# Will this change to a Trainium2 kernel pass its check?

The kernel runs 3 model parts in a row (bertb, ebf, cerebras) on the 8 cores of one Trainium2 chip. It is written with Tile and Bass and kept as a source tree under src/, which a build step joins into one file. The check builds it, runs it in the instruction-level simulator with the race detector on, and compares the outputs with a reference. The source before the change passes.

## The change

~~~diff
--- a/src/bertb/out.py
+++ b/src/bertb/out.py
@@ -1,8 +1,11 @@
 from src.bertb.config import D
+from src.common import order
 from src.common.types import BF16
 def rows(p, part):
     return p.nc.dram_tensor("y0_rows_" + part.name, [part.hi - part.lo, D], BF16)[:, :].rearrange("(r q) f -> q r f", q=part.rows)
-def send(p, r, part, rows):
+def send(p, r, part, rows, after=None):
     r.gather(p.get("y0." + part.name)[:])
+    if after is not None:
+        order.behind(p, r.cc.last_trigger, after)
     p.sp.dma_start(out=p.outs[0][part.lo : part.hi, :].rearrange("(r q) f -> q r f", q=part.rows), in_=rows)
 
--- a/src/cerebras/front.py
+++ b/src/cerebras/front.py
@@ -10,7 +10,7 @@
     y, z, own = p.get("y1.own"), p.new("cerebras.z_own"), p.new("cerebras.zT_own")
     norm.normal_rows(p, z, y, 96)
     evac(p, own[:], transpose_chunks(p, ring, z, 96, 6)[:])
-    r.gather(own[:].rearrange("p c t -> p (c t)"))
+    return r.gather(own[:].rearrange("p c t -> p (c t)"))
 def spread(p, cols):
     h, every = p.new("cerebras.h"), p.get("cerebras.zT")[:].rearrange("p r (c t) -> p r c t", t=96)
     for c in range(KC):
--- a/src/common/exchange.py
+++ b/src/common/exchange.py
@@ -10,16 +10,12 @@
     def close(self):
         self.block.__exit__(None, None, None)
     def gather(self, src, pattern="R p f -> S p R f"):
-        self._send(src, repeat=pattern)
+        return self._send(src, repeat=pattern)
     def all_to_all(self, src, pattern, **sizes):
-        self._send(src, rearrange=pattern, sizes=sizes or None)
+        return self._send(src, rearrange=pattern, sizes=sizes or None)
     def _send(self, src, **how):
         dst, sem = self.dsts[self.n], self.cc.sems[self.n]
         self.n += 1
         inc = self.cc.remote_dma_broadcast_einops(dst, src, remote_sem=sem, **how)
-        self.cc.wait_inc(sem, inc, acquire=[dst])
-def gather(p, dst, src, pattern="R p f -> S p R f", stream=None):
-    r = Round(p, [dst], stream).open()
-    r.gather(src, pattern)
-    r.close()
+        return self.cc.wait_inc(sem, inc, acquire=[dst])
 
--- a/src/common/linear.py
+++ b/src/common/linear.py
@@ -13,20 +13,15 @@
             p.pe.matmul(out[:, at : at + PARTS], lhsT=stationary, rhs=moving, start=False, stop=False, skip_group_check=True)
 def evac(p, out, x, bias=None, scale=None, engine=None, func=None):
     if func is not None:
-        p.act.activation(out, x, func, bias=bias if bias is not None else 0.0, scale=1.0)
-        return
+        return p.act.activation(out, x, func, bias=bias if bias is not None else 0.0, scale=1.0)
     engine = engine or p.evac_engine()
     if scale is not None:
-        p.dve.tensor_scalar(out=out, in0=x, scalar1=bias, scalar2=scale, op0=ALU.add, op1=ALU.mult)
-    elif engine == "dve":
+        return p.dve.tensor_scalar(out=out, in0=x, scalar1=bias, scalar2=scale, op0=ALU.add, op1=ALU.mult)
+    if engine == "dve":
         if bias is None:
-            p.dve.tensor_copy(out, x)
-        else:
-            p.dve.tensor_scalar(out=out, in0=x, scalar1=bias, scalar2=None, op0=ALU.add)
-    elif bias is None:
-        p.act.copy(out, x)
-    else:
-        p.act.activation(out, x, AF.Identity, bias=bias, scale=1.0)
+            return p.dve.tensor_copy(out, x)
+        return p.dve.tensor_scalar(out=out, in0=x, scalar1=bias, scalar2=None, op0=ALU.add)
+    return p.act.copy(out, x) if bias is None else p.act.activation(out, x, AF.Identity, bias=bias, scale=1.0)
 def transpose_chunks(p, ring, src, rows, chunks, parts=PARTS, lo=0):
     ps = ring.next([chunks, rows], BF16, parts)
     for c in range(chunks):
--- /dev/null
+++ b/src/common/order.py
@@ -0,0 +1,8 @@
+from concourse import mybir
+def behind(p, later, earlier):
+    info = mybir.DependencyInfo(mybir.DependencyClass.Sync, mybir.DependencyReason.DATA)
+    p.tc.add_manual_dep(later.ins, earlier.ins.name, info, reason="order")
+def queued(p, later, earlier):
+    info = mybir.DependencyInfo(mybir.DependencyClass.NoSync, mybir.DependencyReason.DATA)
+    p.tc.add_manual_dep(later.ins, earlier.ins.name, info, reason="order")
+
--- a/src/common/stream.py
+++ b/src/common/stream.py
@@ -1,3 +1,4 @@
+from src.common import order
 from src.common.arena import Buf
 from src.common.types import BF16, PARTS
 SLOT = 9216
@@ -7,7 +8,7 @@
         self.key, self.shape, self.source, self.parts = key, list(shape), source, parts
 class Stream:
     def __init__(self, p, loads):
-        self.p, self.loads, self.tiles, self.next = p, loads, {}, 0
+        self.p, self.loads, self.tiles, self.next, self.held, self.owed = p, loads, {}, 0, False, 0
         self.slot = {load.key: i % SLOTS for i, load in enumerate(loads)}
         assert len(self.slot) == len(loads)
     @staticmethod
@@ -16,7 +17,7 @@
     def start(self, n=SLOTS):
         for _ in range(n):
             self._issue()
-    def _issue(self):
+    def _issue(self, after=None):
         if self.next == len(self.loads):
             return
         load, p = self.loads[self.next], self.p
@@ -24,13 +25,25 @@
         self.next += 1
         tile = self.tiles[load.key] = p.arena.sbuf.tile([load.parts, *load.shape], BF16, name=load.key.replace(".", "_"), offset=at)
         for part, src in load.source(p):
-            p.sp.dma_start(out=tile[part], in_=src)
+            dma = p.sp.dma_start(out=tile[part], in_=src)
+            if after is not None:
+                order.behind(p, dma, after)
     def take(self, key):
         assert key in self.tiles, f"{key} is not under way yet"
         return self.tiles[key]
     def done(self, *keys):
         for _ in keys:
-            self._issue()
+            if self.held:
+                self.owed += 1
+            else:
+                self._issue()
+    def hold(self):
+        self.held = True
+    def resume(self, after=None):
+        self.held = False
+        for _ in range(self.owed):
+            self._issue(after)
+        self.owed = 0
 def rows_source(name, lo, n):
     def source(p):
         src = p.ins[name][lo * PARTS : (lo + n) * PARTS, :]
--- a/src/ebf/gate.py
+++ b/src/ebf/gate.py
@@ -30,7 +30,7 @@
             stream.done("in")
     padded(p, cols, ring, z)
     convolve(p, ring, gate)
-    project(p, cols, stream, ring)
+    return project(p, cols, stream, ring)
 def padded(p, cols, ring, z):
     u = p.new("ebf.u")
     for lo in range(0, FC, 6):
@@ -52,6 +52,7 @@
     for m in range(KC):
         ps = ring.next([NEAR])
         features(p, ps[:], lambda k: w[k // KC][:, k % KC, m * 128 : (m + 1) * 128], lambda k: gated[:, k, :], FC)
-        evac(p, pair[:, KC + m, :], ps[:], bias=cols.col(p, "b_out", m))
+        last = evac(p, pair[:, KC + m, :], ps[:], bias=cols.col(p, "b_out", m))
     stream.done("out0", "out1")
+    return last
 
--- a/src/ebf/kv.py
+++ b/src/ebf/kv.py
@@ -16,5 +16,5 @@
     rows(p, ps, [bank.term(p, "b_v", OWN)] + [(own(k), wv[:, k, :]) for k in range(KC)], D)
     stream.done("wk", "wv")
     evac(p, v_own[:], ps[:, :D])
-    r.gather(v_own[:])
+    return r.gather(v_own[:])
 
--- a/src/ebf/out.py
+++ b/src/ebf/out.py
@@ -1,8 +1,10 @@
+from src.common import order
 from src.common.types import BF16
 from src.ebf.config import D, OWN, TOKENS
 def rows(p):
     return p.nc.dram_tensor("y1_rows", [TOKENS, D], BF16)[:, :].rearrange("(r q) f -> q r f", q=OWN)
-def emit(p, r, rows):
+def emit(p, r, rows, after):
     r.gather(p.get("y1.own")[:])
+    order.behind(p, r.cc.last_trigger, after)
     p.sp.dma_start(out=p.outs[1].rearrange("(r q) f -> q r f", q=OWN), in_=rows)
 
--- a/src/schedule.py
+++ b/src/schedule.py
@@ -79,38 +79,42 @@
     cols.turn(p, 7)
     bertb_qkv.emit(p, cols, narrow)
     r = bertb_mix.open_round(p)
+    all_cols[1].turn(p, 7)
+    all_cols[2].turn(p, 7)
+    ebf_front.clear_queries(p)
+    ebf_front.diagonals(p, all_cols[1])
     bertb_attention.emit(p, cols, MAIN)
     bertb_mix.send(p, r, MAIN)
     bertb_attention.emit(p, cols, HEAD)
     bertb_mix.send(p, r, HEAD)
     r.close()
-    all_cols[1].turn(p, 7)
-    all_cols[2].turn(p, 7)
     bertb_qkv.spread_norm_rows(p, bank, narrow)
-    ebf_front.diagonals(p, all_cols[1])
-    ebf_front.clear_queries(p)
     bertb_mix.emit(p, cols, bank, stream, MAIN, wide, narrow)
-    bertb_ffn.emit(p, cols, bank, stream, MAIN, wide, narrow)
+    bertb_ffn.up(p, cols, stream, MAIN, narrow)
+    stream.hold()
+    bertb_ffn.down(p, bank, stream, MAIN, wide)
 def ebf(p, stream, cols, bank, narrow, wide):
     y0_rows = bertb_out.rows(p, MAIN)
     r = ebf_kv.open_round(p, y0_rows)
     ebf_front.own(p, r, cols, narrow)
-    ebf_kv.emit(p, r, cols, bank, stream, wide, narrow)
+    stream.resume(ebf_kv.emit(p, r, cols, bank, stream, wide, narrow))
     ebf_front.halo(p, cols)
     ebf_gate.queries(p, cols, stream, narrow)
-    ebf_gate.emit(p, cols, bank, stream, wide, narrow)
-    bertb_out.send(p, r, MAIN, y0_rows)
+    projected = ebf_gate.emit(p, cols, bank, stream, wide, narrow)
+    bertb_out.send(p, r, MAIN, y0_rows, projected)
     r.close()
     ebf_attention.emit(p, stream)
     ebf_merge.emit(p, cols, bank, stream, wide, narrow)
+    stream.hold()
     ebf_mlp.emit(p, cols, bank, stream, wide, narrow)
 def cerebras(p, stream, all_cols, banks, narrow, wide):
     cols, bank = all_cols[2], banks[2]
     cerebras_tables.consts(p)
     y1_rows, y0_rows = ebf_out.rows(p), bertb_out.rows(p, HEAD)
     r = cerebras_front.open_round(p, y1_rows, y0_rows)
-    cerebras_front.emit(p, r, narrow)
-    ebf_out.emit(p, r, y1_rows)
+    arrived = cerebras_front.emit(p, r, narrow)
+    stream.resume(arrived)
+    ebf_out.emit(p, r, y1_rows, arrived)
     bertb_mix.emit(p, all_cols[0], banks[0], stream, HEAD, wide, narrow, "h")
     cerebras_front.spread(p, cols)
     cerebras_front.residual(p, y1_rows)
~~~

## Review

Nothing has been printed yet beyond the change itself, which holds back weight loads, moves column turns earlier and adds manual dependencies. This call asks in which order src/schedule.py runs its stages, and where each hold and resume would fall among the loads.

~~~text
$ cat -n src/schedule.py | sed -n '1,80p'
1	from src.bertb import attention as bertb_attention
2	from src.bertb import ffn as bertb_ffn
3	from src.bertb import load as bertb_load
4	from src.bertb import mix as bertb_mix
5	from src.bertb import out as bertb_out
6	from src.bertb import plan as bertb_plan
7	from src.bertb import qkv as bertb_qkv
8	from src.bertb.config import HEAD, MAIN
9	from src.cerebras import attention as cerebras_attention
10	from src.cerebras import ffn as cerebras_ffn
11	from src.cerebras import front as cerebras_front
12	from src.cerebras import mix as cerebras_mix
13	from src.cerebras import out as cerebras_out
14	from src.cerebras import plan as cerebras_plan
15	from src.cerebras import qkv as cerebras_qkv
16	from src.cerebras import tables as cerebras_tables
17	from src.common import constants
18	from src.common.arena import Arena, BankRing, Buf
19	from src.common.program import Program
20	from src.common.stream import SLOTS, Stream
21	from src.common.types import BF16
22	from src.ebf import attention as ebf_attention
23	from src.ebf import front as ebf_front
24	from src.ebf import gate as ebf_gate
25	from src.ebf import kv as ebf_kv
26	from src.ebf import merge as ebf_merge
27	from src.ebf import mlp as ebf_mlp
28	from src.ebf import out as ebf_out
29	from src.ebf import plan as ebf_plan
30	STAGES = ["b.load", "b.qkv", "b.attn", "b.mix", "b.ffn", "e.front", "e.kv", "e.gate", "e.attn", "e.merge", "e.mlp"]
31	STAGES += ["c.front", "c.qkv", "c.attn", "c.mix", "c.ffn", "b.head", "c.out"]
32	def hand_over():
33	    return [
34	        Buf("y0.main", [768], BF16, "b.ffn", "e.merge", parts=96),
35	        Buf("y0.head", [768], BF16, "c.front", "b.head", parts=64),
36	        Buf("y1.own", [768], BF16, "e.mlp", "c.front", parts=96),
37	    ]
38	def all_loads():
39	    heads, wo, ffn = cerebras_plan.loads()
40	    again = bertb_plan.loads("h")
41	    return bertb_plan.loads() + ebf_plan.loads() + again[:2] + heads + again[2:6] + wo + again[6:] + ffn
42	def run(tc, ins, outs):
43	    cols = [bertb_plan.columns(), ebf_plan.columns(), cerebras_plan.columns()]
44	    banks = [bertb_plan.row_bank(), ebf_plan.row_bank(), cerebras_plan.row_bank()]
45	    bufs = constants.bufs(STAGES[0], STAGES[-1]) + Stream.bufs(STAGES[0], STAGES[-1]) + hand_over()
46	    bufs += bertb_plan.bufs() + ebf_plan.bufs() + cerebras_plan.bufs()
47	    for x in (*cols, *banks):
48	        bufs += x.bufs()
49	    arena = Arena(tc, STAGES, bufs)
50	    with tc.sbuf_pool(name="small", bufs=6) as small, tc.sbuf_pool(name="arena", bufs=1) as sbuf, tc.psum_pool(name="banks", bufs=1) as psum:
51	        arena.open(sbuf, psum)
52	        p = Program(tc, ins, outs, arena)
53	        p.small = small
54	        stream = Stream(p, all_loads())
55	        narrow, wide = BankRing(arena, [0, 1, 2, 3], "n"), BankRing(arena, [4, 6], "w")
56	        layers(p, stream, cols, banks, narrow, wide)
57	def layers(p, stream, cols, banks, narrow, wide):
58	    load(p, stream, cols, banks)
59	    bertb(p, stream, cols[0], banks[0], cols, narrow, wide)
60	    ebf(p, stream, cols[1], banks[1], narrow, wide)
61	    cerebras(p, stream, cols, banks, narrow, wide)
62	def load(p, stream, cols, banks):
63	    bertb_load.inputs(p)
64	    p.read_index()
65	    bertb_load.projections(p)
66	    constants.emit(p)
67	    cols[0].load(p, p.sp)
68	    constants.load_masks(p)
69	    bertb_qkv.clear(p)
70	    for b in banks:
71	        b.emit(p, p.pool)
72	    cols[1].load(p, p.pool)
73	    stream.start(4)
74	    cols[2].load(p, p.sp)
75	    bertb_load.residuals(p)
76	    stream.start(SLOTS - 4)
77	def bertb(p, stream, cols, bank, all_cols, narrow, wide):
78	    bertb_load.transpose(p, narrow)
79	    cols.turn(p, 7)
80	    bertb_qkv.emit(p, cols, narrow)
~~~

The order of stages up to bertb_qkv.emit is known from src/schedule.py lines 57 to 80. This call asks how src/common/arena.py places buffers over the listed stages, since the column turns, ebf_front.diagonals and ebf_front.clear_queries move to before the attention.

~~~text
$ cat -n src/common/arena.py | sed -n '1,80p'
1	from src.common.types import BANK, F32, PARTS, width
2	SBUF_BYTES = 192 * 1024 - 512
3	class Buf:
4	    def __init__(self, key, free, dtype, first, last, parts=PARTS, slots=1, at=None):
5	        self.key, self.free, self.dtype, self.parts, self.slots, self.at = key, list(free), dtype, parts, slots, at
6	        self.first, self.last = first, last
7	        size = width(dtype)
8	        for n in free:
9	            size *= n
10	        self.slot_bytes = -(-size // 32) * 32
11	        self.bytes = self.slot_bytes * slots
12	class Arena:
13	    def __init__(self, tc, stages, bufs):
14	        self.tc, self.order = tc, {name: i for i, name in enumerate(stages)}
15	        self.bufs, self.turn, self.live = {}, {}, {}
16	        for b in bufs:
17	            assert b.key not in self.bufs, b.key
18	            self.bufs[b.key] = b
19	        self._place()
20	    def _life(self, b):
21	        return self.order[b.first], self.order[b.last]
22	    def _place(self):
23	        placed = [b for b in self.bufs.values() if b.at is not None]
24	        todo = [b for b in self.bufs.values() if b.at is None]
25	        span = lambda b: self._life(b)[1] - self._life(b)[0] + 1
26	        for b in sorted(todo, key=lambda b: (-span(b) // 6, -b.bytes)):
27	            s, e = self._life(b)
28	            assert s <= e, b.key
29	            taken = sorted((o.at, o.at + o.bytes) for o in placed if self._life(o)[0] <= e and s <= self._life(o)[1])
30	            at = 0
31	            for lo, hi in taken:
32	                if at + b.bytes <= lo:
33	                    break
34	                at = max(at, hi)
35	            assert at + b.bytes <= SBUF_BYTES, f"no room for {b.key}: {at + b.bytes} of {SBUF_BYTES}\n{self.table()}"
36	            b.at = at
37	            placed.append(b)
38	    def table(self):
39	        rows = sorted((b for b in self.bufs.values() if b.at is not None), key=lambda b: (self._life(b)[0], b.at))
40	        return "\n".join(f"{b.key:24s} {b.at:7d} +{b.bytes:6d} {b.first}..{b.last}" for b in rows)
41	    def open(self, sbuf, psum):
42	        self.sbuf, self.psum = sbuf, psum
43	    def new(self, key):
44	        b = self.bufs[key]
45	        turn = self.turn[key] = (self.turn.get(key, -1) + 1) % b.slots
46	        name = key.replace(".", "_")
47	        t = self.sbuf.tile([b.parts, *b.free], b.dtype, name=f"{name}_{turn}", offset=b.at + turn * b.slot_bytes)
48	        self.live[key] = t
49	        return t
50	    def get(self, key):
51	        return self.live[key]
52	    def banks(self, bank, free, dtype=F32, parts=PARTS, name="ps"):
53	        size = width(dtype)
54	        for n in free:
55	            size *= n
56	        assert bank * BANK + size <= 8 * BANK, (name, bank, free)
57	        return self.psum.tile([parts, *free], dtype, name=f"{name}_b{bank}", offset=bank * BANK)
58	class BankRing:
59	    def __init__(self, arena, banks, name):
60	        self.arena, self.list, self.name, self.n = arena, list(banks), name, 0
61	    def next(self, free, dtype=F32, parts=PARTS):
62	        bank = self.list[self.n % len(self.list)]
63	        self.n += 1
64	        return self.arena.banks(bank, free, dtype, parts, f"{self.name}{len(free)}")
~~~

src/common/arena.py lines 22 to 37 place each buffer against the stages first..last it declares, and line 47 makes the tile at that fixed offset, so a write before the declared first stage can land in another buffer. This call asks what src/ebf/plan.py declares for the moved ebf tiles.

~~~text
$ cat -n src/ebf/plan.py | sed -n '1,80p'
1	import concourse.bass as bass
2	from src.common.arena import Buf
3	from src.common.columns import Columns, matrix, whole
4	from src.common.rowbank import RowBank
5	from src.common.stream import Load, cols_source, rows_source
6	from src.common.types import BF16, F32
7	from src.ebf.config import COLS, D, FC, FF, HALO, HEADS, KC, MERGE_TAPS, NEAR, OWN, SPAN, TAPS, TOKENS
8	def columns():
9	    cols = Columns("ebf", "b.load", "b.qkv", "e.mlp")
10	    cols.add("taps", TAPS * FC, matrix("ebf_taps"))
11	    cols.add("merge_taps", MERGE_TAPS * FC, matrix("ebf_merge_taps"))
12	    for name, chunks in (("g_a", KC), ("b_a", KC), ("g_g", KC), ("b_g", KC), ("b_q", KC), ("b_k", KC), ("b_o", KC),
13	                         ("b_in", 2 * FC), ("g_s", FC), ("b_s", FC), ("b_out", KC), ("g_m", KC), ("b_m", KC), ("b_mup", FC)):
14	        cols.add(name, chunks, whole("ebf_" + name))
15	    return cols
16	def row_bank():
17	    bank = RowBank("ebf.bias_rows", D, "b.load", "e.mlp")
18	    for name in ("b_v", "b_merge", "b_mdown"):
19	        bank.add(name, "ebf_" + name, 0, D)
20	    for i in range(2):
21	        bank.add(f"b_in{i}", "ebf_b_in", FF + i * D, D)
22	    return bank
23	def loads():
24	    out = [Load("ebf." + key, [KC, D], rows_source("ebf_w_" + key[1], 0, KC)) for key in ("wk", "wv", "wq")]
25	    out += [Load(f"ebf.in{i}", [KC, D], cols_source("ebf_w_in", i * D, D)) for i in (2, 3, 0, 1)]
26	    out += [Load(f"ebf.out{i}", [KC, D], rows_source("ebf_w_out", i * KC, KC)) for i in range(2)]
27	    out += [Load(f"ebf.pos{i}", [HEADS // 2, TOKENS], position_source(i), parts=COLS) for i in range(2)]
28	    out += [Load("ebf.wo", [KC, D], rows_source("ebf_w_o", 0, KC))]
29	    out += [Load(f"ebf.merge{i}", [KC, D], rows_source("ebf_w_merge", i * KC, KC)) for i in range(2)]
30	    out += [Load(f"ebf.mup{i}", [KC, D], cols_source("ebf_w_mup", i * D, D)) for i in range(2)]
31	    return out + [Load(f"ebf.mdown{i}", [KC, D], rows_source("ebf_w_mdown", i * KC, KC)) for i in range(2)]
32	def position_source(half):
33	    def source(p):
34	        src, n, pid = p.ins["ebf_pos_bias"][:, :], HEADS // 2, p.pid
35	        view = lambda step, rows: bass.AP(tensor=src.tensor, offset=half * n * SPAN, ap=[[step, rows], [SPAN, n], [1, SPAN - step * (rows - 1)]])
36	        not_first, is_last = (p.nc.s_assert_within(x >> 3, 0, 1) for x in (pid + 7, pid + 1))
37	        before = p.nc.s_assert_within(not_first + (7 - pid) * OWN + (TOKENS - 1 - 7 * OWN), 0, TOKENS - 1)
38	        after = p.nc.s_assert_within(is_last + (7 - pid) * OWN - 1, 0, TOKENS - 1)
39	        rows = lambda lo, hi: (slice(lo, hi), slice(None), slice(None))
40	        out = [(rows(HALO, HALO + OWN), view(1, OWN)[:, :, bass.ds((7 - pid) * OWN, TOKENS)])]
41	        out.append((rows(0, HALO), view(0, HALO)[:, :, bass.ds(after, TOKENS)]))
42	        return out + [(rows(HALO + OWN, COLS), view(0, HALO)[:, :, bass.ds(before, TOKENS)])]
43	    return source
44	def bufs():
45	    b = []
46	    def add(key, free, first, last, dtype=BF16, **kw):
47	        b.append(Buf("ebf." + key, free, dtype, first, last, **kw))
48	    add("diag", [TAPS * FC, 128], "b.mix", "e.gate")
49	    add("merge_diag", [MERGE_TAPS * FC, 128], "b.mix", "e.merge")
50	    add("z", [D], "e.front", "e.mlp", parts=OWN, slots=2)
51	    add("ends", [2, KC, HALO], "e.front", "e.front")
52	    add("edges", [8, 2 * KC * HALO], "e.front", "e.kv")
53	    add("pick", [2, KC * HALO, 8], "e.kv", "e.kv", F32)
54	    add("halo", [2, KC * HALO], "e.kv", "e.kv", F32)
55	    add("hA", [KC, COLS], "e.front", "e.gate")
56	    add("hG", [KC, COLS], "e.front", "e.gate")
57	    add("k_own", [KC, OWN], "e.kv", "e.kv")
58	    add("v_own", [D], "e.kv", "e.kv", parts=OWN)
59	    add("k_all", [8, KC * OWN], "e.front", "e.attn")
60	    add("v_all", [8, D], "e.front", "e.attn", parts=OWN)
61	    add("qE", [KC, COLS], "e.front", "e.attn")
62	    add("qO", [KC, COLS], "e.front", "e.attn")
63	    add("gate", [FC, COLS], "e.gate", "e.gate")
64	    add("both", [FF], "e.gate", "e.gate", parts=COLS)
65	    add("z_both", [FF], "e.gate", "e.gate", parts=COLS)
66	    add("u", [FC, COLS], "e.gate", "e.gate")
67	    add("gated", [FC, NEAR], "e.gate", "e.gate")
68	    add("pair", [FC, NEAR], "e.gate", "e.merge")
69	    add("s", [TOKENS], "e.attn", "e.attn", F32, parts=COLS, slots=2)
70	    add("p", [TOKENS], "e.attn", "e.attn", parts=COLS, slots=2)
71	    add("pT", [8, COLS], "e.attn", "e.attn", parts=OWN, slots=2)
72	    add("mix", [D], "e.attn", "e.merge", parts=COLS)
73	    add("mixT", [KC, COLS], "e.merge", "e.merge")
74	    add("merged", [FC, OWN], "e.merge", "e.merge")
75	    add("x3", [D], "e.merge", "e.mlp", F32, parts=OWN)
76	    add("hM", [KC, OWN], "e.mlp", "e.mlp")
77	    add("hid", [FC, OWN], "e.mlp", "e.mlp")
78	    return b
~~~

src/common/arena.py lines 43 to 49 showed that new() never checks the stage. This call asks what src/ebf/front.py clears and writes in clear_queries and diagonals, and on which engine.

~~~text
$ cat -n src/ebf/front.py | sed -n '1,70p'
1	from src.common import constants, norm
2	from src.common.linear import transpose_halves
3	from src.common.types import ALU, AX, CORES, PARTS
4	from src.ebf.config import COLS, D, FC, HALO, KC, MERGE_TAPS, OWN, TAPS
5	def own(p, r, cols, ring):
6	    hA, hG, z, ends = p.new("ebf.hA"), p.new("ebf.hG"), p.new("ebf.z"), p.new("ebf.ends")
7	    norm.normal_rows(p, z, p.get("y0.main"), OWN)
8	    zT = transpose_halves(p, ring, z, OWN, KC)
9	    for engine, c, x in zT:
10	        put = p.dve.tensor_copy if engine == "dve" else p.act.copy
11	        for side, lo in ((0, 0), (1, OWN - HALO)):
12	            put(ends[:, side, c, :], x[:, lo : lo + HALO])
13	    r.gather(ends[:].rearrange("p s c t -> p (s c t)"))
14	    spread(p, cols, zT, lambda h, c: h[:, c, HALO : HALO + OWN], hA, hG)
15	def halo(p, cols):
16	    edges, halo = p.get("ebf.edges")[:].rearrange("p r (s f) -> p s f r", s=2), p.new("ebf.halo")
17	    pick = p.new("ebf.pick")
18	    for side, column in ((0, constants.BEFORE), (1, constants.AFTER)):
19	        one = constants.mask(p, column, n=CORES).unsqueeze(1).to_broadcast([PARTS, KC * HALO, CORES])
20	        p.dve.tensor_tensor(out=pick[:, side], in0=edges[:, 1 - side], in1=one, op=ALU.mult)
21	        p.dve.tensor_reduce(out=halo[:, side, :], in_=pick[:, side], axis=AX.X, op=ALU.add)
22	    place = lambda h, c: h[:].rearrange("p c (g f) -> p c g f", f=HALO)[:, c, 0::25, :]
23	    zT = [("dve" if c < 3 else "act", c, halo[:].rearrange("p s (c f) -> p c s f", f=HALO)[:, c]) for c in range(KC)]
24	    spread(p, cols, zT, place, p.get("ebf.hA"), p.get("ebf.hG"))
25	def spread(p, cols, zT, place, hA, hG):
26	    for h, name in ((hA, "a"), (hG, "g")):
27	        for engine, c, x in zT:
28	            norm.affine(p, place(h, c), x, cols.col(p, "g_" + name, c), cols.col(p, "b_" + name, c), engine)
29	def diagonals(p, cols):
30	    for key, name, n in (("ebf.diag", "taps", TAPS * FC), ("ebf.merge_diag", "merge_taps", MERGE_TAPS * FC)):
31	        out = p.new(key)
32	        ident = p.get("ident")[:].unsqueeze(1).to_broadcast([PARTS, n, PARTS])
33	        taps = cols.cols(p, name, n).unsqueeze(2).to_broadcast([PARTS, n, PARTS])
34	        p.pool.tensor_tensor(out=out[:], in0=ident, in1=taps, op=ALU.mult)
35	def clear_queries(p):
36	    p.pool.memset(p.new("ebf.qE")[64:], 0.0)
37	    p.pool.memset(p.new("ebf.qO")[:64], 0.0)
~~~

src/ebf/plan.py lines 48, 49, 61 and 62 declare diag and merge_diag from b.mix and qE and qO from e.front, while the change writes them before the attention stage b.attn. Hazards open so far: bytes shared through src/common/arena.py placement, held loads, and queue order from the new dependencies. This call asks where src/bertb/plan.py places the buffers that are live during bertb's attention, with their first and last stages.

~~~text
$ cat -n src/bertb/plan.py | sed -n '1,80p'
1	import concourse.bass as bass
2	from src.bertb.config import D, FC, HEAD, KC, MAIN, QT, TOKENS
3	from src.common.arena import Buf
4	from src.common.columns import Columns, whole
5	from src.common.rowbank import RowBank
6	from src.common.stream import Load, cols_source, rows_source
7	from src.common.types import BF16, F32
8	def pair_row(name):
9	    def source(p):
10	        v = p.ins[name]
11	        own = v[bass.ds(p.pid * 64, 64)].rearrange("(c f) -> c f", c=1)
12	        shared = v[bass.ds(p.pair * 64 + 512, 64)].rearrange("(c f) -> c f", c=1)
13	        return [(slice(0, 64), own), (slice(64, 128), shared)]
14	    return source
15	def columns():
16	    cols = Columns("bertb", "b.load", "b.load", "b.head")
17	    for name in ("q", "k", "v"):
18	        cols.add(name, 1, pair_row(f"bertb_b_{name}"))
19	    cols.add("g_a", KC, whole("bertb_g_a"))
20	    cols.add("b_a", KC, whole("bertb_b_a"))
21	    cols.add("b_up", FC, whole("bertb_b_up"))
22	    return cols
23	def row_bank():
24	    bank = RowBank("bertb.bias_rows", D, "b.load", "b.head")
25	    for name in ("b_o", "b_down", "g_m", "b_m"):
26	        bank.add(name, "bertb_" + name, 0, D)
27	    return bank
28	def wo_source(half):
29	    def source(p):
30	        src, r0 = p.ins["bertb_w_o"], 4 * half
31	        out = [((slice(0, 64), slice(None), slice(None)), src[r0 * 64 : (r0 + 4) * 64, :].rearrange("(r d) n -> d r n", d=64))]
32	        shared = src[512 + r0 * 32 : 512 + r0 * 32 + 128, :].rearrange("(r d) n -> d r n", d=64)
33	        return out + [((slice(64, 128), slice(odd, 4, 2), slice(None)), shared) for odd in range(2)]
34	    return source
35	def loads(tag=""):
36	    out = [Load(f"bertb.wo{i}{tag}", [4, D], wo_source(i)) for i in range(2)]
37	    out += [Load(f"bertb.up{i}{tag}", [KC, D], cols_source("bertb_w_up", i * D, D)) for i in range(4)]
38	    out += [Load(f"bertb.down{i}{tag}", [KC, D], rows_source("bertb_w_down", i * KC, KC)) for i in range(4)]
39	    return out
40	def bufs():
41	    b = []
42	    def add(key, free, first, last, dtype=BF16, **kw):
43	        b.append(Buf("bertb." + key, free, dtype, first, last, **kw))
44	    add("x", [QT, D], "b.load", "b.load")
45	    add("xT", [KC, TOKENS], "b.load", "b.qkv")
46	    for name in ("wq", "wk", "wv"):
47	        add(name, [KC, 128], "b.load", "b.qkv")
48	    for name in ("qT", "kA", "kB"):
49	        add(name, [TOKENS], "b.load", "b.mix")
50	    add("qB", [TOKENS // 2], "b.qkv", "b.mix")
51	    add("v", [QT, 128], "b.qkv", "b.mix")
52	    add("p", [TOKENS], "b.attn", "b.mix", slots=2)
53	    add("pT", [QT, 128], "b.attn", "b.mix", slots=2)
54	    add("gain", [D], "b.qkv", "b.head")
55	    add("bias", [D], "b.qkv", "b.head")
56	    for part, late, end in ((MAIN, "b.mix", "b.ffn"), (HEAD, "c.front", "b.head")):
57	        name = part.name
58	        add("mix_" + name, [part.tiles, 128], "b.attn", "b.mix")
59	        add("stage_" + name, [part.tiles * 128], "b.attn", "b.mix")
60	        add("mixT_" + name, [8, part.rows], "b.mix", end)
61	        add("x_" + name, [D], "b.load", end, parts=part.rows)
62	        for key, free, dtype in (("z_", [D], BF16), ("hT_", [KC, part.rows], BF16), ("hid_", [FC, part.rows], BF16), ("t_", [D], F32)):
63	            add(key + name, free, late, end, dtype, parts=part.rows if key in ("z_", "t_") else 128)
64	    return b
~~~

The buffer lists of src/common/rowbank.py, src/common/constants.py and the config files are still unread. This call asks what those buffers and the sizes D, KC, FC, TAPS, COLS and the like are, and for the slot size and the slot count of src/common/stream.py.

~~~text
$ grep -rnE 'Buf\(|^[A-Z][A-Z_, 0-9]* = |Part\(' src
src/ebf/config.py:1:TOKENS, D, HEADS, HD, FF = 768, 768, 12, 64, 1536
src/ebf/config.py:2:KC, FC = D // 128, FF // 128
src/ebf/config.py:3:OWN, HALO = 96, 4
src/ebf/config.py:4:COLS = OWN + 2 * HALO
src/ebf/config.py:5:NEAR = OWN + 2
src/ebf/config.py:6:SPAN = 2 * TOKENS - 1
src/ebf/config.py:7:SCALE = 0.125
src/ebf/config.py:8:TAPS, MERGE_TAPS = 7, 3
src/ebf/plan.py:47:        b.append(Buf("ebf." + key, free, dtype, first, last, **kw))
src/ebf/attention.py:5:HALF = TOKENS // 2
src/schedule.py:30:STAGES = ["b.load", "b.qkv", "b.attn", "b.mix", "b.ffn", "e.front", "e.kv", "e.gate", "e.attn", "e.merge", "e.mlp"]
src/schedule.py:34:        Buf("y0.main", [768], BF16, "b.ffn", "e.merge", parts=96),
src/schedule.py:35:        Buf("y0.head", [768], BF16, "c.front", "b.head", parts=64),
src/schedule.py:36:        Buf("y1.own", [768], BF16, "e.mlp", "c.front", parts=96),
src/common/arena.py:2:SBUF_BYTES = 192 * 1024 - 512
src/common/stream.py:3:SLOT = 9216
src/common/stream.py:4:SLOTS = 11
src/common/stream.py:15:        return [Buf("ring", [SLOT // 2], BF16, first, last, slots=SLOTS, at=0)]
src/common/rowbank.py:3:LANES = 4
src/common/rowbank.py:13:        return [Buf(self.key, [-(-len(self.loads) // LANES) * self.width], BF16, self.first, self.last)]
src/common/constants.py:6:EVEN, ODD, LEFT, RIGHT, EVEN_LOW, ODD_LOW, BEFORE, AFTER, WIDTH = 0, 1, 2, 3, 4, 5, 8, 16, 24
src/common/constants.py:9:        Buf("ident", [PARTS], BF16, first, last),
src/common/constants.py:10:        Buf("ones", [PARTS], BF16, first, last),
src/common/constants.py:11:        Buf("masks", [WIDTH], F32, first, last),
src/common/constants.py:12:        Buf("neg_half", [1], F32, first, last),
src/common/columns.py:16:            Buf(self.key + ".rows", [self.blocks(), PARTS], BF16, self.first, self.ready),
src/common/columns.py:17:            Buf(self.key + ".cols", [self.blocks(), PARTS], F32, self.first, self.last),
src/common/exchange.py:2:GROUP = [list(range(CORES))]
src/common/types.py:2:BF16 = mybir.dt.bfloat16
src/common/types.py:3:F32 = mybir.dt.float32
src/common/types.py:4:AF = mybir.ActivationFunctionType
src/common/types.py:5:ALU = mybir.AluOpType
src/common/types.py:6:AX = mybir.AxisListType
src/common/types.py:7:PARTS = 128
src/common/types.py:8:CORES = 8
src/common/types.py:9:BANK = 2048
src/common/types.py:10:EPS = 1e-05
src/cerebras/config.py:1:TOKENS, D, HEADS, HD, FF = 256, 1536, 12, 128, 6144
src/cerebras/config.py:2:KC = D // 128
src/cerebras/config.py:3:OWN, BLOCKS, SPAN = 32, 4, 384
(59 lines in all)
~~~

The sizes of the bertb buffers are not shown yet. This call asks for TOKENS, QT, MAIN and HEAD in src/bertb/config.py, which enter into those sizes.

~~~text
$ cat -n src/bertb/config.py | sed -n '1,20p'
1	TOKENS, D, HEADS, HD, FF = 1280, 768, 12, 64, 3072
2	KC, FC = D // 128, FF // 128
3	SPLIT = 512
4	QT = TOKENS // 128
5	SCALE = 0.125
6	class Part:
7	    def __init__(self, name, tile, tiles, rows, at):
8	        self.name, self.tile, self.tiles, self.rows, self.at = name, tile, tiles, rows, at
9	        self.half = tiles // 2
10	        self.lo, self.hi = tile * 128, (tile + tiles) * 128
11	MAIN = Part("main", 4, 6, 96, 0)
12	HEAD = Part("head", 0, 4, 64, 3)
~~~

The opened round of bertb_mix now has the moved column turns, clears and diagonals inside it. This call asks what open_round allocates in src/bertb/mix.py, what send waits on, and where done issues loads.

~~~text
$ cat -n src/bertb/mix.py | sed -n '1,70p'
1	from src.bertb.config import D, HEAD, KC, MAIN
2	from src.common import exchange, norm
3	from src.common.linear import rows, transpose_halves
4	def open_round(p):
5	    return exchange.Round(p, [p.new("bertb.mixT_" + part.name)[:] for part in (MAIN, HEAD)]).open()
6	def send(p, r, part):
7	    r.all_to_all(p.get("bertb.stage_" + part.name)[:], "R p (S t) -> S p R t", t=part.rows)
8	def emit(p, cols, bank, stream, part, wide, ring, tag=""):
9	    name, n = part.name, part.rows
10	    mixT, hT, z = p.get("bertb.mixT_" + name), p.new("bertb.hT_" + name), p.new("bertb.z_" + name)
11	    ps = wide.next([1024], parts=n)
12	    terms = [(p.get("ident")[:n, :n], p.get("bertb.x_" + name)[:]), bank.term(p, "b_o", n)]
13	    wo = [stream.take(f"bertb.wo{i}{tag}") for i in range(2)]
14	    rows(p, ps, terms + [(mixT[:, r, :], wo[r // 4][:, r % 4, :]) for r in range(8)], D)
15	    stream.done("wo0", "wo1")
16	    mean, rstd = norm.row_stats(p, [ps[:, 0:384], ps[:, 384:768]], n)
17	    norm.normalize(p, z[:], ps[:, :D], mean, rstd)
18	    for engine, c, x in transpose_halves(p, ring, z, n, KC):
19	        norm.affine(p, hT[:, c, :], x, cols.col(p, "g_a", c), cols.col(p, "b_a", c), engine)
~~~

The change splits bertb_ffn.emit into up and down with a hold between. This call asks whether src/bertb/ffn.py emit is exactly those two parts, and which keys each one takes and reports done.

~~~text
$ cat -n src/bertb/ffn.py | sed -n '1,60p'
1	from src.bertb.config import D, FC, KC
2	from src.common import norm
3	from src.common.linear import evac, features, rows
4	from src.common.types import AF
5	def emit(p, cols, bank, stream, part, wide, ring):
6	    up(p, cols, stream, part, ring)
7	    down(p, bank, stream, part, wide)
8	def up(p, cols, stream, part, ring, tag=""):
9	    name, n = part.name, part.rows
10	    hT, hid = p.get("bertb.hT_" + name), p.new("bertb.hid_" + name)
11	    for m in range(FC):
12	        w, at = stream.take(f"bertb.up{m // 6}{tag}"), m % 6 * 128
13	        ps = ring.next([n])
14	        features(p, ps[:], lambda k: w[:, k, at : at + 128], lambda k: hT[:, k, :], KC)
15	        evac(p, hid[:, m, :], ps[:], bias=cols.col(p, "b_up", m), func=AF.Gelu_apprx_tanh)
16	        if m % 6 == 5:
17	            stream.done("up")
18	def down(p, bank, stream, part, wide, tag=""):
19	    name, n = part.name, part.rows
20	    hT, hid = p.get("bertb.hT_" + name), p.get("bertb.hid_" + name)
21	    ps = wide.next([1024], parts=n)
22	    terms = [bank.term(p, "b_down", n)]
23	    w = [stream.take(f"bertb.down{i}{tag}") for i in range(4)]
24	    terms += [(hid[:, k, :], w[k // KC][:, k % KC, :]) for k in range(FC)]
25	    rows(p, ps, terms, D, [(hT[:, c, :], p.get("ident")[:], c * 128) for c in range(KC)])
26	    stream.done("down0", "down1", "down2", "down3")
27	    mean, rstd = norm.row_stats(p, [ps[:, 0:384], ps[:, 384:768]], n)
28	    gain, bias, t = p.get("bertb.gain"), p.get("bertb.bias"), p.new("bertb.t_" + name)
29	    norm.normalize_affine(p, p.new("y0." + name)[:], ps[:, :D], mean, rstd, gain[:n, :], bias[:n, :], t[:])
~~~

src/bertb/ffn.py lines 6 and 7 are up then down, as the change splits it. The change removes the module-level gather of src/common/exchange.py and adds a hold that stream.done heeds. This call asks who in src/ calls exchange.gather, take and done, and where ebf_out, Round, close and order are named.

~~~text
$ grep -rnE 'exchange\.gather|import gather|stream\.(done|take)|ebf_out|Round\(|\.close\(|\border\b' src
src/ebf/kv.py:5:    return exchange.Round(p, [p.new("ebf." + key)[:] for key in ("edges", "k_all", "v_all")] + [y0_rows]).open()
src/ebf/kv.py:7:    hA, wk, wv = p.get("ebf.hA"), stream.take("ebf.wk"), stream.take("ebf.wv")
src/ebf/kv.py:17:    stream.done("wk", "wv")
src/ebf/mlp.py:11:        up, at = stream.take(f"ebf.mup{m // 6}"), m % 6 * 128
src/ebf/mlp.py:16:            stream.done("mup")
src/ebf/mlp.py:17:    down = [stream.take(f"ebf.mdown{i}") for i in range(2)]
src/ebf/mlp.py:20:    stream.done("mdown0", "mdown1")
src/ebf/merge.py:6:    mixT, wo, pair = p.new("ebf.mixT"), stream.take("ebf.wo"), p.get("ebf.pair")
src/ebf/merge.py:12:    stream.done("wo")
src/ebf/merge.py:17:    merged, w = p.get("ebf.merged"), [stream.take(f"ebf.merge{i}") for i in range(2)]
src/ebf/merge.py:21:    stream.done("merge0", "merge1")
src/ebf/gate.py:6:    hA, wq = p.get("ebf.hA"), stream.take("ebf.wq")
src/ebf/gate.py:13:    stream.done("wq")
src/ebf/gate.py:17:        w, ps = stream.take(f"ebf.in{2 + i}"), wide.next([1024], parts=COLS)
src/ebf/gate.py:19:        stream.done("in")
src/ebf/gate.py:25:        w, at = stream.take(f"ebf.in{m // 6}"), m % 6 * 128
src/ebf/gate.py:30:            stream.done("in")
src/ebf/gate.py:51:    w = [stream.take(f"ebf.out{i}") for i in range(2)]
src/ebf/gate.py:56:    stream.done("out0", "out1")
src/ebf/attention.py:12:        c, pos = h // 2, stream.take(f"ebf.pos{h // 6}")
src/ebf/attention.py:22:            stream.done("pos")
src/schedule.py:28:from src.ebf import out as ebf_out
src/schedule.py:86:    r.close()
src/schedule.py:103:    r.close()
src/schedule.py:110:    y1_rows, y0_rows = ebf_out.rows(p), bertb_out.rows(p, HEAD)
src/schedule.py:113:    ebf_out.emit(p, r, y1_rows)
src/schedule.py:127:    r.close()
src/common/arena.py:14:        self.tc, self.order = tc, {name: i for i, name in enumerate(stages)}
src/common/arena.py:21:        return self.order[b.first], self.order[b.last]
src/common/exchange.py:22:    r = Round(p, [dst], stream).open()
src/common/exchange.py:24:    r.close()
src/cerebras/mix.py:13:    mixT, x, wo = p.get("cerebras.mixT"), p.get("cerebras.x"), [stream.take(f"cerebras.wo{i}") for i in range(4)]
src/cerebras/mix.py:23:    stream.done("wo0", "wo1", "wo2", "wo3")
src/cerebras/front.py:8:    return exchange.Round(p, [zT, y1_rows, mixT, hT, y0_rows, parts, y_all]).open()
src/cerebras/ffn.py:7:    up, down = ([stream.take(f"cerebras.{name}{i}") for i in range(2)] for name in ("up", "down"))
src/cerebras/ffn.py:18:    stream.done("up0", "up1", "down0", "down1")
src/cerebras/qkv.py:8:        w, out = stream.take("cerebras.w" + name), p.new(f"cerebras.{name}T")
src/cerebras/qkv.py:13:    w, v = stream.take("cerebras.wv"), p.new("cerebras.v")
src/cerebras/qkv.py:18:    stream.done("wq", "wk", "wv")
src/build.py:179:    order, begun = [], set()
(51 lines in all)
~~~

No line outside src/common/exchange.py showed a caller of exchange.gather. The first resume takes the wait that src/ebf/kv.py returns, and the trigger of y0 waits for project in src/ebf/gate.py. This call asks what src/ebf/gate.py does between, and whether any step before project needs the y0 rows.

~~~text
$ cat -n src/ebf/gate.py | sed -n '1,58p'
1	from src.common import constants, norm
2	from src.common.linear import cuts, evac, features, rows, transpose_halves
3	from src.common.types import AF, ALU, PARTS
4	from src.ebf.config import COLS, D, FC, FF, HALO, KC, NEAR, OWN, SCALE, TAPS
5	def queries(p, cols, stream, ring):
6	    hA, wq = p.get("ebf.hA"), stream.take("ebf.wq")
7	    for m in range(KC):
8	        ps = ring.next([COLS])
9	        features(p, ps[:], lambda k: wq[:, k, m * 128 : (m + 1) * 128], lambda k: hA[:, k, ::-1], KC)
10	        for lo, key in ((0, "ebf.qE"), (64, "ebf.qO")):
11	            half = slice(lo, lo + 64)
12	            evac(p, p.get(key)[half, m, :], ps[half, :], bias=cols.col(p, "b_q", m, lo, lo + 64), scale=SCALE)
13	    stream.done("wq")
14	def emit(p, cols, bank, stream, wide, ring):
15	    hG, both, z = p.get("ebf.hG"), p.new("ebf.both"), p.new("ebf.z_both")
16	    for i in range(2):
17	        w, ps = stream.take(f"ebf.in{2 + i}"), wide.next([1024], parts=COLS)
18	        rows(p, ps, [bank.term(p, f"b_in{i}", COLS)] + [(hG[:, k, :], w[:, k, :]) for k in range(KC)], D)
19	        stream.done("in")
20	        evac(p, both[:, i * D : (i + 1) * D], ps[:, :D], func=AF.Gelu_apprx_tanh)
21	    mean, rstd = norm.row_stats(p, [both[:, lo:hi] for lo, hi in cuts(FF)], COLS)
22	    norm.normalize(p, z[:], both[:], mean, rstd)
23	    gate = p.new("ebf.gate")
24	    for m in range(FC):
25	        w, at = stream.take(f"ebf.in{m // 6}"), m % 6 * 128
26	        ps = ring.next([COLS])
27	        features(p, ps[:], lambda k: w[:, k, at : at + 128], lambda k: hG[:, k, :], KC)
28	        evac(p, gate[:, m, :], ps[:], bias=cols.col(p, "b_in", m), func=AF.Gelu_apprx_tanh)
29	        if m % 6 == 5:
30	            stream.done("in")
31	    padded(p, cols, ring, z)
32	    convolve(p, ring, gate)
33	    project(p, cols, stream, ring)
34	def padded(p, cols, ring, z):
35	    u = p.new("ebf.u")
36	    for lo in range(0, FC, 6):
37	        for engine, c, x in transpose_halves(p, ring, z[:, lo * PARTS :], COLS, 6):
38	            norm.affine(p, u[:, lo + c, :], x, cols.col(p, "g_s", lo + c), cols.col(p, "b_s", lo + c), engine)
39	    for at, column in ((0, constants.LEFT), (HALO + OWN, constants.RIGHT)):
40	        end = u[:, :, at : at + HALO]
41	        p.dve.tensor_scalar(out=end, in0=end, scalar1=constants.mask(p, column), scalar2=None, op0=ALU.mult)
42	def convolve(p, ring, gate):
43	    u, diag, gated = p.get("ebf.u"), p.get("ebf.diag"), p.new("ebf.gated")
44	    for lo, hi in cuts(FC, 4):
45	        ps = ring.next([4, NEAR])
46	        for c in range(lo, hi):
47	            features(p, ps[:, c - lo, :], lambda j: diag[:, j * FC + c, :], lambda j: u[:, c, j : j + NEAR], TAPS)
48	        p.dve.tensor_tensor(out=gated[:, lo:hi, :], in0=ps[:, : hi - lo, :], in1=gate[:, lo:hi, HALO - 1 : HALO - 1 + NEAR], op=ALU.mult)
49	def project(p, cols, stream, ring):
50	    gated, pair = p.get("ebf.gated"), p.new("ebf.pair")
51	    w = [stream.take(f"ebf.out{i}") for i in range(2)]
52	    for m in range(KC):
53	        ps = ring.next([NEAR])
54	        features(p, ps[:], lambda k: w[k // KC][:, k % KC, m * 128 : (m + 1) * 128], lambda k: gated[:, k, :], FC)
55	        evac(p, pair[:, KC + m, :], ps[:], bias=cols.col(p, "b_out", m))
56	    stream.done("out0", "out1")
~~~

src/ebf/kv.py line 5 gives the round's destinations as edges, k_all, v_all and y0_rows, and line 17 has a done under the hold. This call asks in which order src/ebf/kv.py takes, reports done and gathers.

~~~text
$ cat -n src/ebf/kv.py | sed -n '1,22p'
1	from src.common import exchange
2	from src.common.linear import evac, features, rows
3	from src.ebf.config import D, HALO, KC, OWN
4	def open_round(p, y0_rows):
5	    return exchange.Round(p, [p.new("ebf." + key)[:] for key in ("edges", "k_all", "v_all")] + [y0_rows]).open()
6	def emit(p, r, cols, bank, stream, wide, ring):
7	    hA, wk, wv = p.get("ebf.hA"), stream.take("ebf.wk"), stream.take("ebf.wv")
8	    k_own, v_own = p.new("ebf.k_own"), p.new("ebf.v_own")
9	    own = lambda k: hA[:, k, HALO : HALO + OWN]
10	    for m in range(KC):
11	        ps = ring.next([OWN])
12	        features(p, ps[:], lambda k: wk[:, k, m * 128 : (m + 1) * 128], own, KC)
13	        evac(p, k_own[:, m, :], ps[:], bias=cols.col(p, "b_k", m))
14	    r.gather(k_own[:].rearrange("p c t -> p (c t)"))
15	    ps = wide.next([1024], parts=OWN)
16	    rows(p, ps, [bank.term(p, "b_v", OWN)] + [(own(k), wv[:, k, :]) for k in range(KC)], D)
17	    stream.done("wk", "wv")
18	    evac(p, v_own[:], ps[:, :D])
19	    r.gather(v_own[:])
~~~

src/ebf/kv.py lines 14 to 19 gather k_own and then v_own, with the done of line 17 between; src/ebf/gate.py has no reader of y0 rows ahead of project. The question is whether the check agrees that nothing fires.

## Verdict

1. The change moves turns, clears and diagonals ahead of attention, holds loads twice and delays the y0 and y1 triggers.
2. Bytes: by src/common/arena.py lines 26 to 37, of the buffers living to b.ffn, y0.main is highest.
3. diag (126592 to 148096) and merge_diag (113280 to 122496) share bytes with x, xT and wq to wv, declared to b.qkv at the latest; attention buffers last to b.mix and are placed off both.
4. Loads: 11 plus 6 give 17 at the first hold; kv takes wk and wv, indices 10 and 11; resume issues 17 to 22.
5. 11 plus all 24 dones up to the second hold give 35; mlp takes 24 to 27; resume issues 35 to 38. No take fails.
6. Orders: v's arrival needs wk and wv, not held loads; project needs out0 and out1 behind that arrival; y0's trigger follows project. y1 follows zT's arrival, sent earlier. No cycle was found.
7. The y0 queue order weighs most and comes out free of a cycle.

Forecast: passes.

## The check

~~~text
tile_stack_bertb_ebf_cerebras.py: 40 modules, 1318 lines
Relative error of output 0 in the simulator: 3.565e-03
Relative error of output 1 in the simulator: 5.368e-03
Relative error of output 2 in the simulator: 5.931e-03
1 passed
~~~

## What the pass rests on

The run passed, so the free bytes of qE and qO, cleared ahead of attention, remain the strongest guess for what the change's safety rests on. This call asks which lines in lib/concourse/tile_rust.pyi speak of tiles at a fixed offset, of overlap and of release.

~~~text
$ grep -rnE 'offset|overlap|release' lib/concourse/tile_rust.pyi
(library or docs, not printed)
~~~

The answer on tile offsets from lib/ may be terse. This call asks what docs/trainium-docs/programming-models/02-tile.md says about a tile slot that is still live, about explicit offsets and about the deadlock while waiting for a slot.

~~~text
$ grep -rnE 'offset=|deadlock|tile slot|overlap' docs/trainium-docs/programming-models/02-tile.md
(library or docs, not printed)
~~~

docs/trainium-docs/programming-models/02-tile.md line 48 answers for tiles placed with offset=: a tile's first write waits for the last use of each tile written earlier on its bytes. By src/common/arena.py, bertb.p starts at 148096. The question is whether moving qE onto bertb.p's first slot makes the early clear fatal.

The early clear of qE is safe because qE lies on bytes that no buffer of b.attn to b.ffn takes, although its declared life starts at e.front. The patch places qE at 148096, on the first slot of bertb.p, which src/common/arena.py allows since the declared lives do not meet. The clear is now traced before attention, so the first write of bertb.p waits for qE's last use in ebf attention, which itself needs that bertb attention. The build should find a deadlock on tile slots.

~~~diff
--- a/src/ebf/plan.py
+++ b/src/ebf/plan.py
@@ -58,7 +58,7 @@
     add("v_own", [D], "e.kv", "e.kv", parts=OWN)
     add("k_all", [8, KC * OWN], "e.front", "e.attn")
     add("v_all", [8, D], "e.front", "e.attn", parts=OWN)
-    add("qE", [KC, COLS], "e.front", "e.attn")
+    add("qE", [KC, COLS], "e.front", "e.attn", at=148096)
     add("qO", [KC, COLS], "e.front", "e.attn")
     add("gate", [FC, COLS], "e.gate", "e.gate")
     add("both", [FF], "e.gate", "e.gate", parts=COLS)
~~~

Deadlock at the build: Tile's scheduler reports instructions of bertb attention waiting for a tile slot, with ebf_qE_0 live on the bytes of the bertb.p tile's slot; the 8 cores do not run and no outputs are compared.

~~~text
tile_stack_bertb_ebf_cerebras.py: 40 modules, 1318 lines
E   concourse.bass_interp.DeadlockException: Deadlock detected!
E   Tile s1_b3_592 (needed by I-593, InstMatmult from src/bertb/attention.py:22) is waiting for a slot of tag 'offset=6144 bytes=6144 bufs=1 align_bytes=32' of pool 'banks' (bufs=1); all of that tag's slots are held by s1_b3_512.
E   Tile s1_b0_553 (needed by I-554, InstMatmult from src/bertb/attention.py:22) is waiting for a slot of tag 'offset=0 bytes=6144 bufs=1 align_bytes=32' of pool 'banks' (bufs=1); all of that tag's slots are held by s1_b0_473.
E   Tile bertb_p_0_477 (needed by I-482, InstActivation from src/common/softmax.py:6) is waiting for a slot of tag 'offset=148096 bytes=2560 bufs=1 align_bytes=32' of pool 'arena' (bufs=1); live tiles on the bytes of that tag's free slots: ebf_qE_0_463.
E   Tile ebf_wv_1121 (needed by I-1122, InstDMACopy from src/common/stream.py:28) is waiting for a slot of tag 'offset=0 bytes=9216 bufs=1 align_bytes=32' of pool 'arena' (bufs=1); live tiles on the bytes of that tag's free slots: bertb_wo0_196.
E   Tile ebf_wq_1123 (needed by I-1124, InstDMACopy from src/common/stream.py:28) is waiting for a slot of tag 'offset=9216 bytes=9216 bufs=1 align_bytes=32' of pool 'arena' (bufs=1); live tiles on the bytes of that tag's free slots: bertb_wo1_200.
E   Tile ebf_in2_1197 (needed by I-1198, InstDMACopy from src/common/stream.py:28) is waiting for a slot of tag 'offset=18432 bytes=9216 bufs=1 align_bytes=32' of pool 'arena' (bufs=1); all of that tag's slots are held by bertb_up0_204.
E   Tile ebf_in3_1247 (needed by I-1248, InstDMACopy from src/common/stream.py:28) is waiting for a slot of tag 'offset=27648 bytes=9216 bufs=1 align_bytes=32' of pool 'arena' (bufs=1); all of that tag's slots are held by bertb_up1_206.
E   Tile ebf_in0_1297 (needed by I-1298, InstDMACopy from src/common/stream.py:28) is waiting for a slot of tag 'offset=36864 bytes=9216 bufs=1 align_bytes=32' of pool 'arena' (bufs=1); all of that tag's slots are held by bertb_up2_225.
E   Tile ebf_in1_1347 (needed by I-1348, InstDMACopy from src/common/stream.py:28) is waiting for a slot of tag 'offset=46080 bytes=9216 bufs=1 align_bytes=32' of pool 'arena' (bufs=1); all of that tag's slots are held by bertb_up3_227.
E   If the tiles on a line above must be live at the same time, raise bufs= for their tag or give some of them another tag.
E   If tiles on the same bytes must be live at the same time, give one of them other bytes, for example with offset= or a larger ring window.
Core 0 deadlocked waiting for tile slot s1_b3_592 (space=PSUM, bytes=786432, tag=Some("offset=6144 bytes=6144 bufs=1 align_bytes=32_banks_101")) in I-593
Core 0 deadlocked waiting for tile slot s1_b0_553 (space=PSUM, bytes=786432, tag=Some("offset=0 bytes=6144 bufs=1 align_bytes=32_banks_101")) in I-554
Core 0 deadlocked waiting for tile slot bertb_p_0_477 (space=SB, bytes=327680, tag=Some("offset=148096 bytes=2560 bufs=1 align_bytes=32_arena_98")) in I-482
Core 0 deadlocked waiting for tile slot ebf_wv_1121 (space=SB, bytes=1179648, tag=Some("offset=0 bytes=9216 bufs=1 align_bytes=32_arena_98")) in I-1122
Core 0 deadlocked waiting for tile slot ebf_wq_1123 (space=SB, bytes=1179648, tag=Some("offset=9216 bytes=9216 bufs=1 align_bytes=32_arena_98")) in I-1124
Core 0 deadlocked waiting for tile slot ebf_in2_1197 (space=SB, bytes=1179648, tag=Some("offset=18432 bytes=9216 bufs=1 align_bytes=32_arena_98")) in I-1198
Core 0 deadlocked waiting for tile slot ebf_in3_1247 (space=SB, bytes=1179648, tag=Some("offset=27648 bytes=9216 bufs=1 align_bytes=32_arena_98")) in I-1248
Core 0 deadlocked waiting for tile slot ebf_in0_1297 (space=SB, bytes=1179648, tag=Some("offset=36864 bytes=9216 bufs=1 align_bytes=32_arena_98")) in I-1298
Core 0 deadlocked waiting for tile slot ebf_in1_1347 (space=SB, bytes=1179648, tag=Some("offset=46080 bytes=9216 bufs=1 align_bytes=32_arena_98")) in I-1348
(cores stuck: [0]; every core's waits and its program are in check.log)
1 failed
~~~

## Why

The changed kernel passed, as forecast. In src/schedule.py the change moves clear_queries ahead of bertb_attention.emit; src/ebf/plan.py still declares qE from e.front to e.attn, and src/common/arena.py lets buffers share bytes when their declared stages do not meet. The last run fixed qE at 148096, and Tile's scheduler stopped at the build: bertb_p_0, needed by an activation in src/common/softmax.py, waited for its slot while ebf_qE_0 was live on those bytes. That bears out the bytes of qE as one condition for passing; the runs do not isolate qO, the diagonals, the column turns, the held loads or the delayed triggers. In these runs, the build deadlocked where qE shared bytes with a bertb.p tile traced after the clear and needed before qE's last use, and the kernel passed where qE kept its original placement.

Read before the verdict: src/schedule.py:1-80, src/common/arena.py:1-80, src/ebf/plan.py:1-80, src/ebf/front.py:1-70, src/bertb/plan.py:1-80, src/bertb/config.py:1-20, src/bertb/mix.py:1-70, src/bertb/ffn.py:1-60, src/ebf/gate.py:1-58, src/ebf/kv.py:1-22.
